# Will this change to a Trainium2 kernel pass its check?

The kernel runs 3 model parts in a row (electra, cnx2, lstm) on the 8 cores of one Trainium2 chip. It is written with Tile and Bass and kept as a source tree under src/, which a build step joins into one file. The check builds it, runs it in the instruction-level simulator with the race detector on, and compares the outputs with a reference. The source before the change passes.

## The change

~~~diff
--- a/src/cnx2/loads.py
+++ b/src/cnx2/loads.py
@@ -5,8 +5,8 @@
 from src.cnx2.config import D, HALF, KT, MT, TAPS
 class Block:
     pass
-def load(env, b):
-    w, I, add = Block(), lambda n: env.ins[f"cnx2_{n}{b}"], env.stream.add
+def load(env, b, w):
+    I, add = lambda n: env.ins[f"cnx2_{n}{b}"], env.stream.add
     w.up, w.down, w.up_tiles = [], [], []
     def up(k):
         t = env.tile(f"c_wup{b}{k}", [128, 2, HALF], BF16)
@@ -22,12 +22,11 @@
         add(partial(up, k))
     for k in range(0, MT, 4):
         add(partial(down, k))
-    return w
-def vectors(env, b, w):
+def vectors(env, b, w, queue):
     I = lambda n: env.ins[f"cnx2_{n}{b}"]
     parts = [("taps", I("taps").rearrange("j d -> (j d)"))] + [(n, I(n)) for n in ("grn", "g_a", "b_a", "b_down", "ls", "b_up")]
     w.rows = Rows(env, f"c_rows{b}", parts)
-    env.stream.load(w.rows.loads(), queue=env.nc.gpsimd)
+    env.stream.load(w.rows.loads(), queue=queue)
 def columns(env, b, w):
     w.rows.columns(env.tile(f"c_cols{b}", [128, 128], F32), plan.VECS)
     w.bl = env.tile(f"c_bl{b}", [128, KT], F32)
--- a/src/electra/loads.py
+++ b/src/electra/loads.py
@@ -1,5 +1,4 @@
 from functools import partial
-from concourse import bass
 from src.common.consts import BF16, F32
 from src.common.vecs import Rows
 from src.electra import plan
@@ -36,10 +35,6 @@
         w.wup.append(t[:])
         w.up_tiles.append(t)
         load([(t, t[:], I("w_up")[128 * k:128 * k + 128, :])])
-    pid = pool.partition_id()
-    w.xr = env.tile("e_xr", [OWN, D], BF16)
-    load([(w.xr, w.xr[0:LOW, :], I("x")[bass.ds(pid * LOW, LOW), :]), (w.xr, w.xr[LOW:OWN, :], I("x")[bass.ds(pid * HIGH + SPLIT, HIGH), :])], queue=pool)
-    env.c.per_core(env.stream, pool, pid)
     down = I("w_down").rearrange("(k p) n -> p k n", p=128)
     def down_tiles(k):
         t = env.tile(f"e_wdn{k}", [128, 4, D], BF16)
@@ -47,6 +42,17 @@
         return [(t, t[:], down[:, k:k + 4, :])]
     for k in range(0, HT, 4):
         add(partial(down_tiles, k))
+def own_rows(env, w):
+    w.xr = env.tile("e_xr", [OWN, D], BF16)
+    def routes(r):
+        pieces, at = [(w.xr[0:LOW, :], w.x[r // 4][LOW * (r % 4):LOW * (r % 4) + LOW, :])], LOW
+        row, end = SPLIT + HIGH * r, SPLIT + HIGH * (r + 1)
+        while row < end:
+            n = min(end, row // 128 * 128 + 128) - row
+            pieces.append((w.xr[at:at + n, :], w.x[row // 128][row % 128:row % 128 + n, :]))
+            row, at = row + n, at + n
+        return [(r, pieces)]
+    env.ex.send(routes, lambda r: [w.xr[:]])
 def vectors(env, w):
     nc = env.nc
     w.rows.columns(env.tile("e_cols", [128, 128], F32), plan.VECS)
--- a/src/lstm/loads.py
+++ b/src/lstm/loads.py
@@ -12,30 +12,30 @@
     cols = [bass.ds(pid * OWN + D * g, OWN) for g in range(GATES)]
     w_in = I("w_in").rearrange("(k p) n -> p k n", p=128)
     back = I("w_back").rearrange("(r n) c -> r n c", r=8)
-    head, tail = back[:, 0:A, :].rearrange("r p n -> p r n"), back[:, A:OWN, :].rearrange("r (k p) n -> k r p n", p=16)
+    head, tail = back[:, 0:A, :].rearrange("r p n -> p r n"), back[:, A:OWN, :]
     def first():
         w.h0, w.c0 = env.tile("l_start", [SEQ, D], BF16), env.tile("l_c0", [SEQ, OWN], BF16)
         return [(w.h0, w.h0[:], I("h0")[:, :]), (w.c0, w.c0[:], I("c0")[:, bass.ds(pid * OWN, OWN)])]
+    def vectors():
+        w.rows = Rows(env, "l_rows", [("b_in", I("b_in")[0:6 * 128])] + [(n, I(n)) for n in ("b_o", "b_mup", "b_mdown", "g_m", "b_m")])
+        t, bias = w.rows.t, I("b_in").rearrange("(g n) -> g n", g=GATES)
+        return [(t, t[0:4, :], bias[:, bass.ds(pid * OWN, A)]),
+                (t, t[4:6, :].rearrange("q (h c) -> q h c", h=2), bias.rearrange("(q h) n -> q h n", h=2)[:, :, bass.ds(pid * OWN + A, B)]),
+                *w.rows.loads(skip=("b_in",))]
     def tiles(n, out, k):
         t = env.tile(f"l_w{n}{k}", [128, 4, GATES, OWN], BF16)
         out += [t[:, i, :, :] for i in range(4)]
         w.tiles[n].append(t)
         if n == "b" and k >= KA:
-            return [(t, t[:, i, g, :], tail[i][:, :, c]) for i in range(4) for g, c in enumerate(cols)]
+            return [(t, t[:, :, g, :], tail[:, :, c]) for g, c in enumerate(cols)]
         return [(t, t[:, :, g, :], (w_in if n == "i" else head)[:, k:k + 4, c]) for g, c in enumerate(cols)]
+    env.c.per_core(env.stream, env.nc.sync, pid)
     add(first)
+    add(vectors)
     for n, out in (("i", w.wi), ("b", w.wb)):
         for k in range(0, KT, 4):
             add(partial(tiles, n, out, k))
     return w
-def vectors(env, w):
-    I, pool = lambda n: env.ins["lstm_" + n], env.nc.gpsimd
-    pid = pool.partition_id()
-    w.rows = Rows(env, "l_rows", [("b_in", I("b_in")[0:6 * 128])] + [(n, I(n)) for n in ("b_o", "b_mup", "b_mdown", "g_m", "b_m")])
-    t, bias = w.rows.t, I("b_in").rearrange("(g n) -> g n", g=GATES)
-    env.stream.load([(t, t[0:4, :], bias[:, bass.ds(pid * OWN, A)]),
-                     (t, t[4:6, :].rearrange("q (h c) -> q h c", h=2), bias.rearrange("(q h) n -> q h n", h=2)[:, :, bass.ds(pid * OWN + A, B)]),
-                     *w.rows.loads(skip=("b_in",))], queue=pool)
 def post(env, w):
     I, add = lambda n: env.ins["lstm_" + n], env.stream.add
     w.up, w.down = [], []
@@ -44,8 +44,7 @@
         if not tail:
             w.o = env.tile("l_wo", [128, KA, OWN], BF16), env.tile("l_wot", [128, KT - KA, OWN], BF16)
             return [(w.o[0], w.o[0][:], w_o[:, 0:A, :].rearrange("r p c -> p r c"))]
-        rest = w_o[:, A:OWN, :].rearrange("r (k p) c -> k r p c", p=16)
-        return [(w.o[1], w.o[1][:, k, :], rest[k]) for k in range(KT - KA)]
+        return [(w.o[1], w.o[1][:], w_o[:, A:OWN, :])]
     def up_tiles(k):
         t = env.tile(f"l_wup{k}", [128, 4, HOWN], BF16)
         w.up += [t[:, i, :] for i in range(4)]
--- a/src/lstm/recur.py
+++ b/src/lstm/recur.py
@@ -38,16 +38,19 @@
     def warm(self, n):
         self.env.fill.warm(n, plan.WARM)
 BEHIND = {4: [(0, "project")], 6: [(0, "norm")], 7: [(0, "up", 0), (0, "up", 1)], 8: [(0, "up", 2), (0, "down", 0)],
-          9: [(0, "down", 1), (0, "down", 2)], 10: [(1, "project")], 11: [(0, "fold")]}
-TAIL = [(2, "project"), (1, "norm"), (0, "warm", 6), (2, "norm"), (2, "up", 0), (2, "up", 1), (2, "up", 2), (2, "down", 0), (2, "down", 1), (2, "down", 2),
-        (1, "up", 0), (1, "up", 1), (1, "up", 2), (1, "down", 0), (1, "down", 1), (1, "down", 2), (0, "store"), (2, "fold"), (1, "fold"), (2, "store"), (1, "store")]
+          9: [(0, "down", 1), (0, "down", 2)], 10: [(1, "project")], 11: [(1, "norm")]}
+TAIL = [(2, "project"), (1, "up", 0), (1, "up", 1), (1, "up", 2), (1, "down", 0), (1, "down", 1), (1, "down", 2), (2, "norm"), (2, "up", 0), (2, "up", 1),
+        (2, "up", 2), (2, "down", 0), (2, "down", 1), (2, "down", 2), (0, "fold"), (1, "fold"), (0, "store"), (2, "fold"), (1, "store"), (2, "store")]
+TURNS = {0: (32, 96), 1: (96, 160), 2: (160, 224), 3: (224, 288), 4: (288, 384)}
 WARM = 3
 def first(env, w, s0):
     now = gates.Gates(env, 0)
     now.bias(w)
     now.state(w, 0, s0[:])
     return now
-def run(env, w, now, xk, cell, buf):
+def run(env, w, now, x, cell, buf):
+    xk = x.t
+    x.turn(0, SEQ)
     batches, steps = [Behind(env, w, xk, buf, b) for b in range(len(BATCHES))], Steps(env, cell)
     for i in range(STEPS):
         if i == 0:
@@ -58,6 +61,8 @@
         env.stream.go(1, begun=(steps.begun, steps.n))
         prev = buf.trail[:, :, SEQ * i:SEQ * i + SEQ]
         share(env, h, prev)
+        if i in TURNS:
+            x.turn(*TURNS[i])
         if i == 0:
             now.drive(w, xk, step=1)
         if i % 2 == 0 and i + 2 < STEPS:
--- a/src/lstm/share.py
+++ b/src/lstm/share.py
@@ -1,6 +1,6 @@
 from src.lstm.config import KA, KT
 from src.lstm.step import UP
 def share(env, h, dst):
-    env.ex.gather([(dst[:, KA:KT, :], h[UP, 1, :], "R (k p) f -> S (R p) k f", {"k": KT - KA}),
+    env.ex.gather([(dst[:, KA:KT, :], h[UP, 1, :], "R (p k) f -> S (R p) k f", {"k": KT - KA}),
                    (dst[:, 0:KA, :], h[:, 0, :], "R p f -> S p R f", {})], [dst])
 
--- a/src/lstm/start.py
+++ b/src/lstm/start.py
@@ -7,7 +7,7 @@
     hp, s0, cell = env.tile("l_startp", [SEQ, KT * 128], BF16), env.tile("l_s0", [128, KT, SEQ], BF16), env.tile("l_cell", [128, 2, SEQ], F32)
     h = w.h0[:].rearrange("s (r n) -> s r n", r=8)
     nc.gpsimd.tensor_copy(out=hp[:, 0:KA * A].rearrange("s (r p) -> s r p", p=A), in_=h[:, :, 0:A])
-    nc.gpsimd.tensor_copy(out=hp[:, KA * A:].rearrange("s (k r p) -> s k r p", r=8, p=16), in_=h[:, :, A:OWN].rearrange("s r (k p) -> s k r p", p=16))
+    nc.gpsimd.tensor_copy(out=hp[:, KA * A:].rearrange("s (k r p) -> s k r p", r=8, p=16), in_=h[:, :, A:OWN].rearrange("s r (p k) -> s k r p", p=16))
     tp = env.bank(plan.START, [128, KT, SEQ], BF16, "l_h0tp")
     transposes(nc, tp, hp[:], SEQ, KT, eye)
     nc.vector.tensor_copy(out=s0[:], in_=tp[:])
@@ -17,9 +17,9 @@
     nc.vector.tensor_copy(out=cell[:, 0, :], in_=tp[:, 0, :])
     nc.vector.tensor_copy(out=cell[B:128, 1, :], in_=tp[B:128, 1, :])
     return s0, cell
-def by_feature(env, xT):
-    xk, nc = env.tile("l_xk", [128, XT, TOKENS], BF16), env.nc
-    for lo, hi, copy in ((0, 32, nc.vector.tensor_copy), (32, 96, nc.vector.tensor_copy), (96, 192, nc.vector.tensor_copy), (192, 384, nc.gpsimd.tensor_copy)):
-        copy(out=xk[:, :, lo:hi].rearrange("p k t -> p t k"), in_=xT[:, lo:hi, :])
-    return xk
+class ByFeature:
+    def __init__(self, env, xT):
+        self.nc, self.xT, self.t = env.nc, xT, env.tile("l_xk", [128, XT, TOKENS], BF16)
+    def turn(self, lo, hi):
+        self.nc.vector.tensor_copy(out=self.t[:, :, lo:hi].rearrange("p k t -> p t k"), in_=self.xT[:, lo:hi, :])
 
--- a/src/schedule.py
+++ b/src/schedule.py
@@ -13,11 +13,14 @@
 EXP, SQRT, SIGMOID = (getattr(mybir.ActivationFunctionType, n) for n in ("Exp", "Sqrt", "Sigmoid"))
 def electra(env, w, wc, sh):
     env.fill.warm(14, e_plan.WARM)
-    mixed = mix.mix(env, w, *attend.queries(env, w))
+    queries = attend.queries(env, w)
+    e_loads.own_rows(env, w)
+    mixed = mix.mix(env, w, *queries)
     mix.to_tokens(env, mixed, sh.mixK)
+    wl = l_loads.gates(env)
     env.preload(SQRT)
     e_loads.vectors(env, w)
-    c_loads.vectors(env, 1, wc[1])
+    c_loads.vectors(env, 1, wc[1], env.nc.gpsimd)
     c_loads.columns(env, 0, wc[0])
     c_loads.diagonals(env, 0, wc[0])
     env.fill("dve", 20)
@@ -27,6 +30,7 @@
     window.fill(env, yT, sh.win)
     e_hand.collect(env, e_hand.rows(env, w, v, rn), sh.lo, sh.hi)
     env.fill.warm(14, e_plan.WARM)
+    return wl
 def block(env, b, blocks, win, x, sh):
     w = blocks[b]
     h = conv.norm(env, b, w, conv.conv(env, b, w, win))
@@ -50,15 +54,15 @@
     env.fill.warm(16, c_plan.WARM)
     win = window.next_window(env, x, sh.po[0], sh.pr[0])
     window.keep(env, x, sh.pr[0])
-    l_loads.vectors(env, wl)
+    env.c.selectors()
     x = block(env, 1, w, win, x, sh)
     window.add_own(env, x, sh.po[1])
     down.merge(env, sh.po[1], sh.pr[1], halo=False)
     s0, cell = start.start(env, wl)
     env.preload(SIGMOID)
     x2 = window.output(env, x, sh.pr[1])
-    env.stream.go()
     l_loads.post(env, wl)
+    env.stream.go(2)
     c_hand.publish(env, x2, sh.xT)
     l_loads.split(env, wl)
     return x2, s0, cell
@@ -70,16 +74,15 @@
         env.fill = Fill(env)
         env.c = Consts(nc, arena)
         env.preload(EXP)
-        we = e_loads.first(env)
+        we, wc = e_loads.first(env), [c_loads.Block() for _ in range(2)]
+        c_loads.vectors(env, 0, wc[0], nc.scalar)
         sh = Shared(env)
         with exchange.opened(tc, sh.all(), 12) as env.ex:
             e_loads.second(env, we)
-            wc = [c_loads.load(env, b) for b in range(2)]
-            c_loads.vectors(env, 0, wc[0])
+            for b in range(2):
+                c_loads.load(env, b, wc[b])
             env.stream.go(5)
-            electra(env, we, wc, sh)
-            wl = l_loads.gates(env)
-            env.c.selectors()
+            wl = electra(env, we, wc, sh)
             x2, s0, cell = cnx2(env, wc, wl, sh)
             c_hand.collect(env, c_hand.rows(env, x2), sh.y1c)
             now = recur.first(env, wl, s0)
@@ -89,5 +92,5 @@
             c_hand.store(env, sh.y1c)
         buf = recur.Buffers(env)
         with exchange.opened(tc, buf.all(), 24) as env.ex:
-            recur.run(env, wl, now, start.by_feature(env, sh.xT), cell, buf)
+            recur.run(env, wl, now, start.ByFeature(env, sh.xT), cell, buf)
 
~~~

## Review

The change moves several loads, replaces the electra row load by an exchange, and permutes the order of LSTM rows in KA..KT. How does src/schedule.py order the loads, the stream releases and the exchange scopes in the old code?

~~~text
$ cat -n src/schedule.py | sed -n '1,80p'
1	from concourse import mybir
2	from src.cnx2 import conv, down, grn, hand as c_hand, loads as c_loads, up, window
3	from src.common import exchange
4	from src.common.arena import Arena
5	from src.common.consts import Consts, SLOTS
6	from src.common.env import Env
7	from src.common.fill import Fill
8	from src.common.stream import Stream
9	from src.electra import attend, ffn, hand as e_hand, loads as e_loads, mix, plan as e_plan, proj
10	from src.cnx2 import plan as c_plan
11	from src.lstm import loads as l_loads, plan as l_plan, recur, start
12	from src.shared import Shared
13	EXP, SQRT, SIGMOID = (getattr(mybir.ActivationFunctionType, n) for n in ("Exp", "Sqrt", "Sigmoid"))
14	def electra(env, w, wc, sh):
15	    env.fill.warm(14, e_plan.WARM)
16	    mixed = mix.mix(env, w, *attend.queries(env, w))
17	    mix.to_tokens(env, mixed, sh.mixK)
18	    env.preload(SQRT)
19	    e_loads.vectors(env, w)
20	    c_loads.vectors(env, 1, wc[1])
21	    c_loads.columns(env, 0, wc[0])
22	    c_loads.diagonals(env, 0, wc[0])
23	    env.fill("dve", 20)
24	    env.fill.warm(14, e_plan.WARM)
25	    x1T, x1 = proj.attention_output(env, w, sh.mixK)
26	    yT, v, rn = e_hand.finish(env, w, ffn.up(env, w, x1T), x1)
27	    window.fill(env, yT, sh.win)
28	    e_hand.collect(env, e_hand.rows(env, w, v, rn), sh.lo, sh.hi)
29	    env.fill.warm(14, e_plan.WARM)
30	def block(env, b, blocks, win, x, sh):
31	    w = blocks[b]
32	    h = conv.norm(env, b, w, conv.conv(env, b, w, win))
33	    x = window.residual(env, b, w, x if b else window.turned(x), halo=b == 0)
34	    hid, ss = up.up(env, b, w, h)
35	    grn.share(env, ss, sh.ss[b])
36	    if b == 0:
37	        c_loads.columns(env, 1, blocks[1])
38	        c_loads.diagonals(env, 1, blocks[1])
39	    env.fill("dve", 12)
40	    env.fill.warm(20, c_plan.WARM)
41	    grn.scale(env, hid, grn.factor(env, b, w, sh.ss[b]))
42	    env.fill("dve", 14)
43	    down.down(env, b, w, hid, sh.po[b])
44	    return x
45	def cnx2(env, w, wl, sh):
46	    x = block(env, 0, w, window.by_feature(env, sh.win), sh.win, sh)
47	    window.add_own(env, x, sh.po[0])
48	    down.merge(env, sh.po[0], sh.pr[0], halo=True)
49	    env.fill("dve")
50	    env.fill.warm(16, c_plan.WARM)
51	    win = window.next_window(env, x, sh.po[0], sh.pr[0])
52	    window.keep(env, x, sh.pr[0])
53	    l_loads.vectors(env, wl)
54	    x = block(env, 1, w, win, x, sh)
55	    window.add_own(env, x, sh.po[1])
56	    down.merge(env, sh.po[1], sh.pr[1], halo=False)
57	    s0, cell = start.start(env, wl)
58	    env.preload(SIGMOID)
59	    x2 = window.output(env, x, sh.pr[1])
60	    env.stream.go()
61	    l_loads.post(env, wl)
62	    c_hand.publish(env, x2, sh.xT)
63	    l_loads.split(env, wl)
64	    return x2, s0, cell
65	def run(tc, ins, outs):
66	    nc = tc.nc
67	    with tc.sbuf_pool(name="arena", bufs=1) as sbuf, tc.psum_pool(name="banks", bufs=1) as psum, tc.manual_schedule():
68	        arena = Arena(sbuf, psum, [*SLOTS, *e_plan.SLOTS, *c_plan.SLOTS, *l_plan.SLOTS])
69	        env = Env(tc, nc, ins, outs, arena, Stream(tc))
70	        env.fill = Fill(env)
71	        env.c = Consts(nc, arena)
72	        env.preload(EXP)
73	        we = e_loads.first(env)
74	        sh = Shared(env)
75	        with exchange.opened(tc, sh.all(), 12) as env.ex:
76	            e_loads.second(env, we)
77	            wc = [c_loads.load(env, b) for b in range(2)]
78	            c_loads.vectors(env, 0, wc[0])
79	            env.stream.go(5)
80	            electra(env, we, wc, sh)
~~~

What order and contents do the electra loads and vectors have?

~~~text
$ cat -n src/electra/loads.py | sed -n '1,60p'
1	from functools import partial
2	from concourse import bass
3	from src.common.consts import BF16, F32
4	from src.common.vecs import Rows
5	from src.electra import plan
6	from src.electra.config import D, E, HID, HIGH, HT, KT, LOW, OWN, SPLIT, TT
7	NORMS = ("g_a", "b_a", "g_m", "b_m")
8	class Weights:
9	    pass
10	def first(env):
11	    w, I, nc, load = Weights(), lambda n: env.ins["electra_" + n], env.nc, env.stream.load
12	    w.x = [env.tile(f"e_in{a}", [128, D], BF16) for a in range(TT)]
13	    w.wqk, w.wv = env.tile("e_wqk", [128, KT, 2 * E], BF16), env.tile("e_wv", [128, KT, E], BF16)
14	    w.first = env.tile("e_first", [128, 128], BF16)
15	    proj = lambda n: I(n).rearrange("(k p) e -> p k e", p=128)
16	    row = lambda n: I(n).rearrange("(o n) -> o n", o=1)
17	    x = [(t, t[:], I("x")[128 * a:128 * a + 128, :]) for a, t in enumerate(w.x)]
18	    nc.gpsimd.memset(w.first[:], 0.0)
19	    load([(w.wqk, w.wqk[:, :, E * j:E * j + E], proj(f"w_{n}")) for j, n in enumerate("qk")], queue=nc.scalar)
20	    load([(w.first, w.first[0:1, 0:E], row("b_q")), (w.first, w.first[0:1, E:2 * E], row("b_k")), (w.first, w.first[1:2, 0:E], row("b_v"))], queue=nc.scalar)
21	    for a in (0, 1, 2, 3, 4):
22	        load([x[a]])
23	    load([(w.wv, w.wv[:], proj("w_v"))], queue=nc.scalar)
24	    return w
25	def second(env, w):
26	    I, add, load, pool = lambda n: env.ins["electra_" + n], env.stream.add, env.stream.load, env.nc.gpsimd
27	    wo = env.tile("e_wo", [128, KT, D], BF16)
28	    w.wo = [wo[:, k, :] for k in range(KT)]
29	    by_k = I("w_o").rearrange("(r k p) n -> k r p n", r=8, p=16)
30	    load([(wo, wo[:, k, :], by_k[k]) for k in range(KT)])
31	    w.rows = Rows(env, "e_rows", [(n, I(n)) for n in (*NORMS, "b_o", "b_up", "b_down")])
32	    load(w.rows.loads(), queue=pool)
33	    w.wup, w.wdn, w.up_tiles = [], [], []
34	    for k in range(KT):
35	        t = env.tile(f"e_wup{k}", [128, HID], BF16)
36	        w.wup.append(t[:])
37	        w.up_tiles.append(t)
38	        load([(t, t[:], I("w_up")[128 * k:128 * k + 128, :])])
39	    pid = pool.partition_id()
40	    w.xr = env.tile("e_xr", [OWN, D], BF16)
41	    load([(w.xr, w.xr[0:LOW, :], I("x")[bass.ds(pid * LOW, LOW), :]), (w.xr, w.xr[LOW:OWN, :], I("x")[bass.ds(pid * HIGH + SPLIT, HIGH), :])], queue=pool)
42	    env.c.per_core(env.stream, pool, pid)
43	    down = I("w_down").rearrange("(k p) n -> p k n", p=128)
44	    def down_tiles(k):
45	        t = env.tile(f"e_wdn{k}", [128, 4, D], BF16)
46	        w.wdn += [t[:, i, :] for i in range(4)]
47	        return [(t, t[:], down[:, k:k + 4, :])]
48	    for k in range(0, HT, 4):
49	        add(partial(down_tiles, k))
50	def vectors(env, w):
51	    nc = env.nc
52	    w.rows.columns(env.tile("e_cols", [128, 128], F32), plan.VECS)
53	    w.spread = {}
54	    for n, bank in zip(NORMS, plan.SPREAD):
55	        w.spread[n] = env.tile(f"e_s{n}", [OWN, D], BF16)
56	        y = env.bank(bank, [OWN, D], F32, f"e_sp{n}")
57	        for k in range(KT):
58	            lhsT, rhs = w.rows.on_columns(n, k, OWN)
59	            nc.tensor.matmul(out=y[:, 128 * k:128 * k + 128], lhsT=lhsT, rhs=rhs, start=True, stop=True)
60	        nc.scalar.copy(out=w.spread[n][:], in_=y[:])
~~~

schedule.py lines 14 to 80 showed the order of phases and two go calls so far, at lines 60 and 79. How does src/common/stream.py queue and release the loads, and how does it pass count arguments?

~~~text
$ cat -n src/common/stream.py | sed -n '1,35p'
1	from collections import deque
2	from concourse import mybir
3	RING = 16
4	WAIT = mybir.DependencyInfo(mybir.DependencyClass.Sync, mybir.DependencyReason.DATA)
5	class Stream:
6	    def __init__(self, tc):
7	        self.tc, self.n = tc, 0
8	        self.ring = [tc.alloc_semaphore(f"stream{i}") for i in range(RING)]
9	        self.queue, self.after, self.begun = deque(), None, None
10	    def load(self, loads, queue=None):
11	        tc = self.tc
12	        queue = queue or tc.nc.sync
13	        if queue is tc.nc.gpsimd:
14	            sem = tc.alloc_semaphore(f"stream_pool{self.n}")
15	        else:
16	            sem = self.ring[self.n % RING]
17	        self.n += 1
18	        tiles = list({id(t): t for t, _, _ in loads}.values())
19	        with tc.tile_critical(name=f"stream{self.n}", done={(sem, 16 * len(loads)): tiles}):
20	            if self.after is not None and queue is tc.nc.sync:
21	                tc.add_manual_dep(tc.active_crit_inst, self.after.ins.name, WAIT, reason="the stream stands still until here")
22	                self.after = None
23	            if self.begun is not None:
24	                queue.wait_ge(*self.begun)
25	                self.begun = None
26	            for _, dst, src in loads:
27	                queue.dma_start(out=dst, in_=src).then_inc(sem, 16)
28	    def add(self, group):
29	        self.queue.append(group)
30	    def go(self, groups=1000, after=None, begun=None):
31	        if not self.queue:
32	            return
33	        self.after, self.begun = after, begun
34	        for _ in range(min(groups, len(self.queue))):
35	            self.load(self.queue.popleft()())
~~~

Which slots does src/cnx2/plan.py declare, with which regions?

~~~text
$ grep -rnE . src/cnx2/plan.py
1:from src.common.arena import Slot
2:SLOTS = [Slot("c_win0", 832, "load", "down0"), Slot("c_xT", 4608, "load", "pass"), Slot("c_y1c", 6144, "load", "recur")]
3:for _b in range(2):
4:    SLOTS += [
5:        Slot(f"c_ssall{_b}", 384, "load", f"down{_b}"),
6:        Slot(f"c_po{_b}", 1248, "load", f"down{_b}"), Slot(f"c_pr{_b}", 1248, "load", f"down{_b}"),
7:        *(Slot(f"c_wup{_b}{k}", 6144, "load", f"up{_b}") for k in range(0, 6, 2)), *(Slot(f"c_wdn{_b}{k}", 6144, "load", f"down{_b}") for k in range(0, 12, 4)),
8:        Slot(f"c_rows{_b}", 256, "load", f"up{_b}"),
9:        Slot(f"c_cols{_b}", 512, "load", f"down{_b}"), Slot(f"c_bl{_b}", 32, "load", f"down{_b}"),
10:        Slot(f"c_diag{_b}", 10752, "load", f"conv{_b}"),
11:        Slot(f"c_n{_b}", 128, f"conv{_b}", f"conv{_b}"), Slot(f"c_z{_b}", 1536, f"conv{_b}", f"conv{_b}"),
12:        Slot(f"c_h{_b}", 1152, f"conv{_b}", f"up{_b}"), Slot(f"c_hid{_b}", 2304, f"up{_b}", f"down{_b}"),
13:        Slot(f"c_sq{_b}", 2304, f"up{_b}", f"up{_b}"), Slot(f"c_ss{_b}", 64, f"up{_b}", f"down{_b}"),
14:        Slot(f"c_g{_b}", 384, f"up{_b}", f"down{_b}"),
15:        Slot(f"c_x{_b}", 2496, f"conv{_b}", "down1"),
16:    ]
17:SLOTS += [Slot("c_wink", 832, "hand", "conv0"), Slot("c_win1", 1248, "down0", "conv1"), Slot("c_x2", 1152, "down1", "recur"), Slot("c_y1", 1536, "pass", "recur")]
18:CONV, NORM, UP, GRN, DOWN, VECS, ROWS, WARM = (0, 1), (2, 3), (4, 5, 6), 7, (0, 1, 4, 5), 6, 2, 3
~~~

Hazards to settle: (1) ring semaphore reuse in stream.py line 16; (2) go counts; (3) xk columns read before their turn; (4) the row permutation. How does recur.py use the columns and batches?

~~~text
$ cat -n src/lstm/recur.py | sed -n '1,80p'
1	from functools import partial
2	from concourse import mybir
3	from src.common.consts import BF16, F32
4	from src.lstm import fold, gates, loads, mlp, out, plan
5	from src.lstm.share import share
6	from src.lstm.step import BANKS, Steps
7	from src.lstm.config import BATCHES, D, KT, SEQ, STEPS, T, TOKENS
8	SQRT = mybir.ActivationFunctionType.Sqrt
9	class Buffers:
10	    def __init__(self, env):
11	        n = range(len(BATCHES))
12	        self.trail = env.tile("l_trail", [128, KT, TOKENS], BF16)
13	        self.x, self.got, self.out = ([env.tile(f"l_{t}{b}", [T, D], BF16) for b in n] for t in ("x", "got", "out"))
14	        self.stats = [env.tile(f"l_xst{b}", [T, 8, 6], F32) for b in n]
15	        for t in self.out:
16	            env.nc.gpsimd.memset(t[:], 0.0)
17	    def all(self):
18	        return [t[:] for t in (self.trail, *self.x, *self.stats, *self.got, *self.out)]
19	class Behind:
20	    def __init__(self, env, w, xk, buf, b):
21	        self.env, self.w, self.xk, self.buf, self.b = env, w, xk, buf, b
22	    def project(self):
23	        out.project(self.env, self.w, self.b, self.xk, self.buf.trail, self.buf.x[self.b], self.buf.stats[self.b])
24	    def norm(self):
25	        zT = mlp.norm(self.env, self.b, self.buf.x[self.b], self.buf.stats[self.b], last=self.b == len(BATCHES) - 1)
26	        self.mlp = mlp.Mlp(self.env, self.w, self.b, zT)
27	    def up(self, m):
28	        self.mlp.up(m)
29	    def down(self, n):
30	        self.mlp.down(n)
31	        if n == 2:
32	            self.mlp.send(self.buf.got[self.b])
33	    def fold(self):
34	        y2 = fold.fold(self.env, self.w, self.b, self.buf.x[self.b], self.buf.got[self.b])
35	        fold.collect(self.env, self.b, y2, self.buf.out[self.b])
36	    def store(self):
37	        fold.store(self.env, self.b, self.buf.out[self.b])
38	    def warm(self, n):
39	        self.env.fill.warm(n, plan.WARM)
40	BEHIND = {4: [(0, "project")], 6: [(0, "norm")], 7: [(0, "up", 0), (0, "up", 1)], 8: [(0, "up", 2), (0, "down", 0)],
41	          9: [(0, "down", 1), (0, "down", 2)], 10: [(1, "project")], 11: [(0, "fold")]}
42	TAIL = [(2, "project"), (1, "norm"), (0, "warm", 6), (2, "norm"), (2, "up", 0), (2, "up", 1), (2, "up", 2), (2, "down", 0), (2, "down", 1), (2, "down", 2),
43	        (1, "up", 0), (1, "up", 1), (1, "up", 2), (1, "down", 0), (1, "down", 1), (1, "down", 2), (0, "store"), (2, "fold"), (1, "fold"), (2, "store"), (1, "store")]
44	WARM = 3
45	def first(env, w, s0):
46	    now = gates.Gates(env, 0)
47	    now.bias(w)
48	    now.state(w, 0, s0[:])
49	    return now
50	def run(env, w, now, xk, cell, buf):
51	    batches, steps = [Behind(env, w, xk, buf, b) for b in range(len(BATCHES))], Steps(env, cell)
52	    for i in range(STEPS):
53	        if i == 0:
54	            products, reads = [partial(now.drive, w, xk, (b,), step=0) for b in range(BANKS)], [*w.tiles["i"], w.wiB, xk]
55	        else:
56	            products, reads = [partial(now.state, w, i, prev, (b,)) for b in range(BANKS)], [*w.tiles["b"], w.wbB, buf.trail]
57	        h = steps.run(now.tiles, i, products, reads)
58	        env.stream.go(1, begun=(steps.begun, steps.n))
59	        prev = buf.trail[:, :, SEQ * i:SEQ * i + SEQ]
60	        share(env, h, prev)
61	        if i == 0:
62	            now.drive(w, xk, step=1)
63	        if i % 2 == 0 and i + 2 < STEPS:
64	            then = gates.Gates(env, i // 2 + 1)
65	            then.bias(w)
66	            then.drive(w, xk, (2, 0))
67	        elif i % 2 and i + 1 < STEPS:
68	            then.drive(w, xk, (1,))
69	        if i == 5:
70	            loads.fold_norm(env, w)
71	        for b, stage, *args in BEHIND.get(i, ()):
72	            getattr(batches[b], stage)(*args)
73	        if i + 1 < STEPS:
74	            if i not in BEHIND:
75	                then.warm(WARM)
76	            if i % 2:
77	                now = then
78	    env.preload(SQRT)
79	    for b, stage, *args in TAIL:
80	        getattr(batches[b], stage)(*args)
~~~

How do the LSTM gates read bias, xk and weights for a given step?

~~~text
$ cat -n src/lstm/gates.py | sed -n '1,34p'
1	from src.common.consts import F32
2	from src.lstm import plan
3	from src.lstm.config import A, KT, SEQ, XT
4	SLOTS = ((0, 1), (2, 3, 4), (5,))
5	BIAS = (4, 5, 0, 1, 2, 3)
6	def stationary(w, small, slot, k):
7	    return small[:, k, 128 * slot:128 * slot + 128] if slot < 2 else w[k][:, slot - 2, 0:A]
8	class Gates:
9	    def __init__(self, env, pair):
10	        self.env, self.pair = env, pair
11	        self.tiles = [env.bank(bank, [128, n, 2, SEQ], F32, f"l_g{pair}_{bank}") for bank, n in zip(plan.GATE_BANKS[pair % 2], (2, 3, 8))]
12	    def bias(self, w, banks=(0, 1, 2)):
13	        for b in banks:
14	            for i, c in enumerate(SLOTS[b]):
15	                lhsT, rhs = w.rows.on_partitions("b_in", BIAS[c], 2 * SEQ)
16	                self.add(self.tiles[b][:, i, :, :].rearrange("p b q -> p (b q)"), lhsT, rhs, start=i == 0)
17	    def drive(self, w, xk, banks=(0, 1, 2), step=None):
18	        which, n = (slice(0, 2), 2) if step is None else (slice(step % 2, step % 2 + 1), 1)
19	        at, done = SEQ * (2 * self.pair + which.start), []
20	        for b in banks:
21	            for i, c in enumerate(SLOTS[b]):
22	                out = self.tiles[b][:, i, which, :].rearrange("p b q -> p (b q)")
23	                done += [self.add(out, stationary(w.wi, w.wiB, c, k), xk[:, k % XT, at:at + n * SEQ]) for k in range(KT)]
24	        return done[0], done[-1]
25	    def add(self, out, lhsT, rhs, start=False):
26	        return self.env.nc.tensor.matmul(out=out, lhsT=lhsT, rhs=rhs, start=start, stop=False, skip_group_check=True)
27	    def warm(self, n):
28	        rest = self.tiles[2][:].rearrange("p s b q -> p (s b q)")[:, 2 * SEQ:]
29	        for _ in range(n):
30	            self.env.nc.tensor.matmul(out=rest, lhsT=self.env.c.eye[:], rhs=self.env.c.ones[:, 0:512 - 2 * SEQ], start=False, stop=True, skip_group_check=True)
31	    def state(self, w, step, prev, banks=(0, 1, 2)):
32	        done = [self.add(self.tiles[b][:, i, step % 2, :], stationary(w.wb, w.wbB, c, k), prev[:, k, :])
33	                for b in banks for i, c in enumerate(SLOTS[b]) for k in range(KT)]
34	        return done[0], done[-1]
~~~

What pid and queue does src/lstm/loads.py use, and which groups does post add?

~~~text
$ cat -n src/lstm/loads.py | sed -n '1,80p'
1	from functools import partial
2	from concourse import bass
3	from src.common.consts import ALU, BF16, F32, SEL_OFF
4	from src.common.vecs import Rows
5	from src.lstm import plan
6	from src.lstm.config import A, B, D, GATES, HOWN, HT, KA, KT, OWN, SEQ, XT
7	class Weights:
8	    pass
9	def gates(env):
10	    w, pid, I, add = Weights(), env.nc.sync.partition_id(), lambda n: env.ins["lstm_" + n], env.stream.add
11	    w.wi, w.wb, w.tiles = [], [], {"i": [], "b": []}
12	    cols = [bass.ds(pid * OWN + D * g, OWN) for g in range(GATES)]
13	    w_in = I("w_in").rearrange("(k p) n -> p k n", p=128)
14	    back = I("w_back").rearrange("(r n) c -> r n c", r=8)
15	    head, tail = back[:, 0:A, :].rearrange("r p n -> p r n"), back[:, A:OWN, :].rearrange("r (k p) n -> k r p n", p=16)
16	    def first():
17	        w.h0, w.c0 = env.tile("l_start", [SEQ, D], BF16), env.tile("l_c0", [SEQ, OWN], BF16)
18	        return [(w.h0, w.h0[:], I("h0")[:, :]), (w.c0, w.c0[:], I("c0")[:, bass.ds(pid * OWN, OWN)])]
19	    def tiles(n, out, k):
20	        t = env.tile(f"l_w{n}{k}", [128, 4, GATES, OWN], BF16)
21	        out += [t[:, i, :, :] for i in range(4)]
22	        w.tiles[n].append(t)
23	        if n == "b" and k >= KA:
24	            return [(t, t[:, i, g, :], tail[i][:, :, c]) for i in range(4) for g, c in enumerate(cols)]
25	        return [(t, t[:, :, g, :], (w_in if n == "i" else head)[:, k:k + 4, c]) for g, c in enumerate(cols)]
26	    add(first)
27	    for n, out in (("i", w.wi), ("b", w.wb)):
28	        for k in range(0, KT, 4):
29	            add(partial(tiles, n, out, k))
30	    return w
31	def vectors(env, w):
32	    I, pool = lambda n: env.ins["lstm_" + n], env.nc.gpsimd
33	    pid = pool.partition_id()
34	    w.rows = Rows(env, "l_rows", [("b_in", I("b_in")[0:6 * 128])] + [(n, I(n)) for n in ("b_o", "b_mup", "b_mdown", "g_m", "b_m")])
35	    t, bias = w.rows.t, I("b_in").rearrange("(g n) -> g n", g=GATES)
36	    env.stream.load([(t, t[0:4, :], bias[:, bass.ds(pid * OWN, A)]),
37	                     (t, t[4:6, :].rearrange("q (h c) -> q h c", h=2), bias.rearrange("(q h) n -> q h n", h=2)[:, :, bass.ds(pid * OWN + A, B)]),
38	                     *w.rows.loads(skip=("b_in",))], queue=pool)
39	def post(env, w):
40	    I, add = lambda n: env.ins["lstm_" + n], env.stream.add
41	    w.up, w.down = [], []
42	    w_o, up = I("w_o").rearrange("(r n) c -> r n c", r=8), I("w_mup").rearrange("(k p) n -> p k n", p=128)
43	    def output(tail):
44	        if not tail:
45	            w.o = env.tile("l_wo", [128, KA, OWN], BF16), env.tile("l_wot", [128, KT - KA, OWN], BF16)
46	            return [(w.o[0], w.o[0][:], w_o[:, 0:A, :].rearrange("r p c -> p r c"))]
47	        rest = w_o[:, A:OWN, :].rearrange("r (k p) c -> k r p c", p=16)
48	        return [(w.o[1], w.o[1][:, k, :], rest[k]) for k in range(KT - KA)]
49	    def up_tiles(k):
50	        t = env.tile(f"l_wup{k}", [128, 4, HOWN], BF16)
51	        w.up += [t[:, i, :] for i in range(4)]
52	        return [(t, t[:], up[:, k:k + 4, :])]
53	    def down_tile(k):
54	        t = env.tile(f"l_wdn{k}", [128, D], BF16)
55	        w.down.append(t[:])
56	        return [(t, t[:], I("w_mdown")[128 * k:128 * k + 128, :])]
57	    add(partial(output, False))
58	    add(partial(output, True))
59	    for k in range(0, KT, 4):
60	        add(partial(up_tiles, k))
61	    for k in range(HT):
62	        add(partial(down_tile, k))
63	def split(env, w):
64	    w.wiB, w.wbB = (env.tile(f"l_w{n}B", [128, KT, GATES * B], BF16) for n in "ib")
65	    for to, of in ((w.wiB, w.wi), (w.wbB, w.wb)):
66	        for k in range(KT):
67	            env.nc.vector.tensor_copy(out=to[:, k, :].rearrange("p (g n) -> p g n", g=GATES), in_=of[k][:, :, A:OWN])
68	def selector(env, w):
69	    v, w.sel = env.tile("l_selv", [128, XT, OWN], F32), env.tile("l_sel", [128, XT, OWN], BF16)
70	    env.nc.gpsimd.iota(v[:], pattern=[[-128, XT], [1, OWN]], base=0, channel_multiplier=-1, allow_small_or_imprecise_dtypes=True)
71	    env.nc.vector.tensor_scalar(out=w.sel[:], in0=v[:], scalar1=env.c.scalar(SEL_OFF), scalar2=0.0, op0=ALU.add, op1=ALU.is_equal)
72	def fold_norm(env, w):
73	    nc = env.nc
74	    w.rows.columns(env.tile("l_cols", [128, 128], F32), plan.VECS)
75	    w.wg, w.bg = env.tile("l_wg", [128, KT, HOWN], BF16), env.tile("l_bg", [128, 16], F32)
76	    b = w.bg[:, 4:10].bitcast(BF16)
77	    nc.vector.tensor_copy(out=b, in_=w.rows.col("b_m", KT))
78	    y = env.bank(plan.START, [128, HT], F32, "l_bgp")
79	    for m in range(HT):
80	        for k in range(KT):
~~~

recur.py lines 61 to 68 and gates.py lines 18 to 23 showed the columns read: at i == 0 pair 1 reads SEQ * 2 up to SEQ * 4, against TURNS[0] of 32 to 96. What are SEQ, STEPS, TOKENS and the batches in src/lstm/config.py?

~~~text
$ grep -rnE . src/lstm/config.py
1:STEPS, SEQ, D, HID = 12, 32, 1536, 3072
2:TOKENS, X = STEPS * SEQ, 768
3:KT, XT = D // 128, X // 128
4:OWN, HOWN = D // 8, HID // 8
5:HT = HOWN // 128
6:EPS = 1e-5
7:EIGHT = ("core_a", "core_b", "hbm")
8:SPEC = {"lstm_w_o": (None, EIGHT), "lstm_b_o": (EIGHT,), "lstm_w_mup": (None, EIGHT), "lstm_b_mup": (EIGHT,), "lstm_w_mdown": (EIGHT, None)}
9:GATES = 4
10:A, B = 128, 64
11:KA = 8
12:BATCHES = ((0, 4), (4, 8), (8, 12))
13:T = 128
~~~

config.py line 1 gave SEQ 32, STEPS 12: pair 1 reads columns 64 to 128 at i == 0. Where does lib/concourse deal with a read of memory that was not written, so that the outcome of such a read can be named?

~~~text
$ grep -rnE '[Uu]ninit|unwritten|never written|not written|read before' lib/concourse
(library or docs, not printed)
~~~

bass_interp_rust.pyi lines 453 to 465 say unwritten bytes or another tensor's raise by default. Other hazards can fire earlier. How many groups does each go release in electra and cnx2?

~~~text
$ grep -rnE 'STREAM|slot\(|env\.ex|\.xr\b|window\.|LOW|HIGH' src
src/electra/proj.py:26:STREAM = 5
src/electra/proj.py:31:    env.stream.go(STREAM, after=p.first)
src/electra/proj.py:33:    v, rn = norm(env, 1, y, w.xr[:], plan.NORM1, w.rows.col("g_a", KT), w.rows.col("b_a", KT), x1T[:])
src/electra/mix.py:7:from src.electra.config import E, HEADS, HIGH, KT, LOW, OWN, SPLIT, TOKENS, TT
src/electra/mix.py:49:            nc.scalar.copy(out=out[:, :, 0:LOW], in_=mp[0][0:E, :].rearrange("p (s j) -> p s j", j=LOW))
src/electra/mix.py:51:    nc.vector.tensor_copy(out=out[:, :, LOW:OWN], in_=mp[1][0:E, :].rearrange("p (s j) -> p s j", j=HIGH))
src/electra/mix.py:60:    env.ex.scatter(mixK[:], mixed[:], "R (k p) S c -> S (R p) k c", k=KT)
src/electra/config.py:3:LOW, HIGH, SPLIT = 32, 48, 256
src/electra/config.py:4:OWN = LOW + HIGH
src/electra/hand.py:4:from src.electra.config import D, HIGH, HT, KT, LOW, OWN, SPLIT
src/electra/hand.py:21:        return [(0, [(lo[a:a + LOW, r // 4, :], y0[0:LOW, :]), (hi[b:b + HIGH, r // 2, :], y0[LOW:OWN, :])])]
src/electra/hand.py:22:    env.ex.send(routes, lambda r: [lo[:], hi[:]])
src/electra/loads.py:6:from src.electra.config import D, E, HID, HIGH, HT, KT, LOW, OWN, SPLIT, TT
src/electra/loads.py:40:    w.xr = env.tile("e_xr", [OWN, D], BF16)
src/electra/loads.py:41:    load([(w.xr, w.xr[0:LOW, :], I("x")[bass.ds(pid * LOW, LOW), :]), (w.xr, w.xr[LOW:OWN, :], I("x")[bass.ds(pid * HIGH + SPLIT, HIGH), :])], queue=pool)
src/cnx2/down.py:27:    env.ex.send(routes, lambda r: [po[:], pr[:]])
src/cnx2/grn.py:5:STREAM = (2, 3)
src/cnx2/grn.py:7:    env.ex.gather([(every[:], ss[:], "R p m -> S p R m", {})], [every[:]])
src/cnx2/grn.py:14:    env.stream.go(STREAM[b], after=arrived)
src/cnx2/hand.py:8:    env.ex.send(routes, lambda r: [xT[:]])
src/cnx2/hand.py:20:    env.ex.send(routes, lambda r: [y1c[:]])
src/cnx2/window.py:3:from src.electra.config import HIGH, KT as E_KT, LOW, OWN
src/cnx2/window.py:6:        p, at = r // 2, HALO + HIGH * (r % 2)
src/cnx2/window.py:7:        out = [(t, [(win[:, at:at + HIGH, :], yT[:, LOW:OWN, :])]) for t in (r, r ^ 1)]
src/cnx2/window.py:9:            out += [(t, [(win[:, RIGHT, :], yT[:, LOW:LOW + HALO, :])]) for t in (r - 2, r - 1)]
src/cnx2/window.py:13:    env.ex.send(routes, lambda r: [win[:]])
src/cnx2/conv.py:8:STREAM = (4, 4)
src/cnx2/conv.py:18:    env.stream.go(STREAM[b], after=first)
src/schedule.py:27:    window.fill(env, yT, sh.win)
src/schedule.py:33:    x = window.residual(env, b, w, x if b else window.turned(x), halo=b == 0)
src/schedule.py:46:    x = block(env, 0, w, window.by_feature(env, sh.win), sh.win, sh)
src/schedule.py:47:    window.add_own(env, x, sh.po[0])
src/schedule.py:51:    win = window.next_window(env, x, sh.po[0], sh.pr[0])
src/schedule.py:52:    window.keep(env, x, sh.pr[0])
src/schedule.py:55:    window.add_own(env, x, sh.po[1])
src/schedule.py:59:    x2 = window.output(env, x, sh.pr[1])
src/schedule.py:75:        with exchange.opened(tc, sh.all(), 12) as env.ex:
src/schedule.py:91:        with exchange.opened(tc, buf.all(), 24) as env.ex:
src/common/exchange.py:18:    def slot(self):
src/common/exchange.py:24:        slot = self.slot()
(46 lines in all)
~~~

go(2) after post leaves 7 groups for recur. What do the docs say of a manual_schedule region without engines=?

~~~text
$ grep -rnE 'remote_dma_fused|def tile_critical|done: |rid is None|own core|itself' docs
(library or docs, not printed)
~~~

02-tile.md line 184 says, of a manual_schedule region without engines=, that each engine keeps its own instructions in the sequence in which the kernel wrote them and that Tile adds the waits the data needs. Does src/lstm/start.py show the engine and tile of the start copies that stand ahead of the turns?

~~~text
$ cat -n src/lstm/start.py | sed -n '1,24p'
1	from src.common.consts import BF16, F32
2	from src.common.norms import transposes
3	from src.lstm import plan
4	from src.lstm.config import A, B, KA, KT, OWN, SEQ, TOKENS, XT
5	def start(env, w):
6	    nc, eye = env.nc, env.c.eye
7	    hp, s0, cell = env.tile("l_startp", [SEQ, KT * 128], BF16), env.tile("l_s0", [128, KT, SEQ], BF16), env.tile("l_cell", [128, 2, SEQ], F32)
8	    h = w.h0[:].rearrange("s (r n) -> s r n", r=8)
9	    nc.gpsimd.tensor_copy(out=hp[:, 0:KA * A].rearrange("s (r p) -> s r p", p=A), in_=h[:, :, 0:A])
10	    nc.gpsimd.tensor_copy(out=hp[:, KA * A:].rearrange("s (k r p) -> s k r p", r=8, p=16), in_=h[:, :, A:OWN].rearrange("s r (k p) -> s k r p", p=16))
11	    tp = env.bank(plan.START, [128, KT, SEQ], BF16, "l_h0tp")
12	    transposes(nc, tp, hp[:], SEQ, KT, eye)
13	    nc.vector.tensor_copy(out=s0[:], in_=tp[:])
14	    tp = env.bank(plan.START, [128, 2, SEQ], BF16, "l_c0tp")
15	    for i, at in enumerate((0, B)):
16	        nc.tensor.transpose(out=tp[:, i, :], in_=w.c0[:, at:at + A], identity=eye[0:SEQ, 0:SEQ])
17	    nc.vector.tensor_copy(out=cell[:, 0, :], in_=tp[:, 0, :])
18	    nc.vector.tensor_copy(out=cell[B:128, 1, :], in_=tp[B:128, 1, :])
19	    return s0, cell
20	def by_feature(env, xT):
21	    xk, nc = env.tile("l_xk", [128, XT, TOKENS], BF16), env.nc
22	    for lo, hi, copy in ((0, 32, nc.vector.tensor_copy), (32, 96, nc.vector.tensor_copy), (96, 192, nc.vector.tensor_copy), (192, 384, nc.gpsimd.tensor_copy)):
23	        copy(out=xk[:, :, lo:hi].rearrange("p k t -> p t k"), in_=xT[:, lo:hi, :])
24	    return xk
~~~

start.py lines 20 to 24 showed the old copies of l_xk, all ahead of the first step in program order. One hazard fires on read lines: columns 96 to 127 are read at i == 0 and written at i == 1. Left open are the DMA shape rule for the flattened tails and the ring semaphore shift. What does the check report on the changed kernel?

## Verdict

1. start.by_feature (lines 20-24) wrote columns 0 to 384 of l_xk before recur.run. The change writes 0:32 first and the rest by TURNS, after share in steps 0 to 4.
2. SEQ is 32 (config.py line 1). At i == 0 the turn writes 32:96. Then recur.py lines 63-66 call then.drive for pair 1, banks 2 and 0; gates.py lines 18-23 give at = 32 * 2 * 1 = 64 and width 2 * 32 = 64, so 64:128 is read. Columns 96:128 are written by the turn at i == 1 (96:160). In the manual_schedule region of schedule.py line 67 each engine issues in written order and Tile adds the waits that the data needs (02-tile.md line 184); the turn at i == 1 is written after the read, so nothing orders that later write before this read.
3. Later turns suffice: pair 2 at i == 2 ends at 192 against 224, pair 3 at i == 4 at 256 against 384.
4. bass_interp_rust.pyi lines 453-465: by default a read of unwritten bytes, or of another tensor's, raises.
5. Permutation: w_back, w_o, h0 and share all move to (p k): consistent. Whether DMA accepts the unequal shapes stays open.
6. Groups: 4 + 12 + 8 = 24; releases 5, 5, 4, 2, 4, 3 leave one, l_wb8; post adds 8 and go(2) takes l_wb8 before split; seven remain.
7. Completion tracking of own_rows and ring semaphore reuse were not fully closed; weighed as open, less than step 2.

Forecast: bad read.

## The check

~~~text
tile_stack_electra_cnx2_lstm.py: 42 modules, 1473 lines
E   concourse.bass_interp.WorkerFailure: Worker process crashed during simulation: 1 (exit code 1), 2 (exit code 1), 3 (exit code 1), 4 (exit code 1), 5 (exit code 1), 6 (exit code 1), 7 (exit code 1), 8 (exit code 1)
E   Worker 1 raised RuntimeError: Attempt to read data for sbuf tensor l_xk_3314 (id: 143) accessed memory that's potentially conflicting with
E     - c_wdn04_727 (debug: Some(OpDebugInfo(OpDebugInfoData { op_name: None, tensorizer_id: None, filename: Some("tile_stack_electra_cnx2_lstm.py"), lineno: Some(81), bass_funcname: Some("common_arena__Arena.tile"), kernel_name: Some("test_tile_stack_electra_cnx2_lstm:timed_kernel"), 
E    [len(self.mem_ids) = 212]
E   caused by RuntimeError: in instruction I-3515: OpDebugInfo(OpDebugInfoData { op_name: None, tensorizer_id: None, filename: Some("tile_stack_electra_cnx2_lstm.py"), lineno: Some(1210), bass_funcname: Some("lstm_gates__Gates.add"), kernel_name: Some("test_tile_stack_electra_cnx2_lstm:timed_kernel"), 
E   (The other workers' errors are in this exception's `raised`, and on stderr.)
1 failed
~~~

## Finding the cause

The run answered the open question of the outcome: the read fails on l_xk at Gates.add, over bytes last written through c_wdn04, as the step 0 turn leaves columns 96:128 out. Does moving the first boundary of TURNS from 96 to 128 make the changed kernel pass?

The message names l_xk, read in Gates.add, at bytes last written through c_wdn04: the part of l_xk that holds them was not yet filled. At i == 0, recur.run makes Gates for pair 1 and calls drive for banks 2 and 0. With SEQ 32 (config.py line 1) gates.py line 19 gives at = 32 * 2 * 1 = 64 and line 23 reads n * SEQ = 2 * 32 = 64 columns, so 64:128. The new TURNS entry for 0 fills just 32:96, and 96:160 follows at i == 1, after that read in program order. The old by_feature copied all 384 columns ahead of run in program order. The later entries reach far enough: 224 against 192 at i == 2, and 384 against 256 at i == 4.

~~~diff
--- a/src/lstm/recur.py
+++ b/src/lstm/recur.py
@@ -41,7 +41,7 @@
           9: [(0, "down", 1), (0, "down", 2)], 10: [(1, "project")], 11: [(1, "norm")]}
 TAIL = [(2, "project"), (1, "up", 0), (1, "up", 1), (1, "up", 2), (1, "down", 0), (1, "down", 1), (1, "down", 2), (2, "norm"), (2, "up", 0), (2, "up", 1),
         (2, "up", 2), (2, "down", 0), (2, "down", 1), (2, "down", 2), (0, "fold"), (1, "fold"), (0, "store"), (2, "fold"), (1, "store"), (2, "store")]
-TURNS = {0: (32, 96), 1: (96, 160), 2: (160, 224), 3: (224, 288), 4: (288, 384)}
+TURNS = {0: (32, 128), 1: (128, 160), 2: (160, 224), 3: (224, 288), 4: (288, 384)}
 WARM = 3
 def first(env, w, s0):
     now = gates.Gates(env, 0)
~~~

The read of l_xk at step 0 finds columns 64:128 filled, and the kernel likely passes. The ring semaphore shift, the arena overlaps and the own_rows completion were not closed by read lines and could still show up behind this failure.

~~~text
tile_stack_electra_cnx2_lstm.py: 42 modules, 1473 lines
Relative error of output 0 in the simulator: 2.967e-03
Relative error of output 1 in the simulator: 4.986e-03
Relative error of output 2 in the simulator: 6.097e-03
1 passed
~~~

## Why

In src/lstm/recur.py the change fills l_xk in pieces: columns 0 to 32 before the loop and, at i == 0, the TURNS entry 32 to 96. In the same pass then.drive for pair 1, banks 2 and 0, reads columns 64 to 128 (src/lstm/gates.py lines 19 and 23). Columns 96 to 128 were copied at i == 1, after that read in program order. The failed run names l_xk, read in Gates.add, and c_wdn04, but no columns. The patch moved just the boundary between the turns at i == 0 and i == 1 from 96 to 128, and the check passed.

In these runs, the kernel failed where a drive came in program order before the copy of some l_xk columns it reads, and held where those copies came before it.

Read before the verdict: src/schedule.py:1-80, src/electra/loads.py:1-60, src/common/stream.py:1-35, src/lstm/recur.py:1-80, src/lstm/gates.py:1-34, src/lstm/loads.py:1-80, src/lstm/start.py:1-24.
